# Will this change to a Trainium2 kernel pass its check?

The kernel runs 3 model parts in a row (retnet, hunyuan, clip) on the 8 cores of one Trainium2 chip. It is written with Tile and Bass and kept as a source tree under src/, which a build step joins into one file. The check builds it, runs it in the instruction-level simulator with the race detector on, and compares the outputs with a reference. The source before the change passes.

## The change

~~~diff
--- a/src/common/norms.py
+++ b/src/common/norms.py
@@ -21,18 +21,17 @@
     y0 = (magic - v.view(np.int32) // 2).astype(np.int32).view(np.float32).astype(np.float64)
     r = v.astype(np.float64) * y0 * y0
     mid, half = (r.max() + r.min()) / 2, (r.max() - r.min()) / 2
-    nodes = mid + half * np.cos(np.pi * (np.arange(5) + 0.5) / 5)
-    scale, *rest = np.polyfit(nodes, nodes**-0.5, 4)
+    nodes = mid + half * np.cos(np.pi * (np.arange(4) + 0.5) / 4)
+    scale, *rest = np.polyfit(nodes, nodes**-0.5, 3)
     return float(magic), float(scale), [float(c / scale) for c in reversed(rest)]
 RSQRT_MAGIC, RSQRT_SCALE, RSQRT_COEFFICIENTS = rsqrt_polynomial()
 def rsqrt_dve(L, v, y, r, p):
-    vector, bits, (a0, a1, a2, a3) = L.nc.vector, mybir.dt.int32, RSQRT_COEFFICIENTS
+    vector, bits, (a0, a1, a2) = L.nc.vector, mybir.dt.int32, RSQRT_COEFFICIENTS
     vector.tensor_scalar(y.bitcast(bits), v.bitcast(bits), -0.5, RSQRT_MAGIC, op0=ALU.mult, op1=ALU.add)
     vector.tensor_tensor(r, y, y, op=ALU.mult)
     vector.tensor_tensor(r, r, v, op=ALU.mult)
-    vector.scalar_tensor_tensor(p, r, a3, r, op0=ALU.add, op1=ALU.mult)
-    for a in (a2, a1):
-        vector.scalar_tensor_tensor(p, p, a, r, op0=ALU.add, op1=ALU.mult)
+    vector.scalar_tensor_tensor(p, r, a2, r, op0=ALU.add, op1=ALU.mult)
+    vector.scalar_tensor_tensor(p, p, a1, r, op0=ALU.add, op1=ALU.mult)
     vector.scalar_tensor_tensor(y, p, a0, y, op0=ALU.add, op1=ALU.mult)
     return y
 
--- a/src/hunyuan/loads.py
+++ b/src/hunyuan/loads.py
@@ -71,7 +71,7 @@
     src = L.ins["w_down"].rearrange("(t p) n -> p t n", p=128)
     rooms = ("wdn", "wdn", "wdn_rest")
     L.wdn = [tile(L, room, "w_down", [128, HT, c1 - c0], BF) for room, (c0, c1) in zip(rooms, DOWN_COLS)]
-    w_down = [Load(t, (t[:], src[:, :, c0:c1]), short=True) for t, (c0, c1) in zip(L.wdn, DOWN_COLS)]
+    w_down = [Load(t, (t[:], src[:, :, c0:c1])) for t, (c0, c1) in zip(L.wdn, DOWN_COLS)]
     load_later(L, [*upper, *lower, *L.co_rest, *w_up, *w_down], L.Vall[:])
 def load_later(L, loads, after=None):
     if after is not None:
--- a/src/hunyuan/plan.py
+++ b/src/hunyuan/plan.py
@@ -27,7 +27,7 @@
 late0 w36 R0 late1 E00 R1 M200 E01 M210 M201 E02 M211 M202 E10 M212 V00 R2 M300 E11 V01 M310 M301 E12 M311 V02
 M302 E20 M312 V10 R3 E21 V11 E22 V12 X0 E30 V20 E31 V21 E32 text V22 V30 V31 V32 X1
 """
-ORDER_PROJ = "kv0 tn0 kv1 tn1 vec add2 base tm0 w37 tm1 gain tell o0 o4 o8"
+ORDER_PROJ = "kv0 tn0 kv1 tn1 vec add2 base tm0 w97 tm1 gain tell o0 o4 o8"
 ORDER_CROSS = """
 q0 cob q1 n0 q2 n1 s0 q3 n2 s1 t0 load s2 v0 n3 t1 s3 v1 t2 w22 m0 v2 t3 c0 share3 v3 m1 c1 m2 w14 c2
 """
~~~

## Review

The diff shortens the polynomial in src/common/norms.py, drops short=True from the w_down loads in src/hunyuan/loads.py and turns w37 into w97 in src/hunyuan/plan.py. Starting from these names: where are rsqrt_dve, RSQRT_COEFFICIENTS, the short flag, the wdn rooms and the order names used in src/?

~~~text
$ grep -rnE 'rsqrt_dve|rsqrt_polynomial|RSQRT_|short\b|wdn|ORDER_PROJ|load_later' src
src/retnet/ffn.py:5:from src.common.norms import RSQRT_SCALE, rsqrt_dve
src/retnet/ffn.py:14:    s = RSQRT_SCALE ** 2
src/retnet/ffn.py:17:    rsqrt_dve(L, mse[:], L.rs2[b][:], r[:], p[:])
src/retnet/ffn.py:32:        product(L, ps[:], ((L.hidT[b][:, j], L.wdn.row(j)[:, c:c + DV]) for j in range(NE)))
src/retnet/loads.py:73:    L.wdn = Tiled(lambda n: tile(L, "wdn", "wdn", [P, n, D], BF), NE, 2)
src/retnet/loads.py:74:    for load in L.wdn.loads(L.ins["w_down"].rearrange("(p j) n -> p j n", j=NE)):
src/hunyuan/layer.py:17:    ORDER_ATTENTION, ORDER_CROSS, LAST_PRODUCT, ORDER_DOWN, ORDER_PROJ, ORDER_QKV, ORDER_UP, STEPS, down_steps,
src/hunyuan/layer.py:59:    run(L, ORDER_PROJ, STEPS)
src/hunyuan/plan.py:30:ORDER_PROJ = "kv0 tn0 kv1 tn1 vec add2 base tm0 w37 tm1 gain tell o0 o4 o8"
src/hunyuan/ffn.py:88:    product(L, d[:, 0:c1 - c0], ((L.hid[:, ht, tt, :], L.wdn[i][:, ht, :]) for ht in range(HT)))
src/hunyuan/loads.py:29:def plan_wmod(L, c0, n, room, pieces=1, short=False):
src/hunyuan/loads.py:33:    upper = [Load(wa, (wa[:], src[0:128, c]), short=short) for (wa, _), c in zip(tiles, cols)]
src/hunyuan/loads.py:34:    lower = [Load(wb, (wb[:], src[128:176, c]), short=short) for (_, wb), c in zip(tiles, cols)]
src/hunyuan/loads.py:39:    return [Load(t, (t[:], src), short=True) for t, src in zip(L.wqkv, sources)]
src/hunyuan/loads.py:45:    return [Load(L.memx, (L.memx[:], mem), short=True), Load(L.wckv, *weights, short=True)]
src/hunyuan/loads.py:46:def plan_square(L, name, room, rows="(t p) n -> p t n", per=2, short=False):
src/hunyuan/loads.py:48:    return w, w.loads(L.ins[name].rearrange(rows, p=128), short)
src/hunyuan/loads.py:50:    L.wm01, upper, lower = plan_wmod(L, 0, 22 * 128, "wm01", pieces=2, short=True)
src/hunyuan/loads.py:56:    L.wm2, *m2 = plan_wmod(L, 22 * 128, 11 * 128, "wm2", short=True)
src/hunyuan/loads.py:57:    load_later(L, [*plan_wqkv(L), *m2[0], *m2[1], *plan_text(L), *plan_late_vectors(L)])
src/hunyuan/loads.py:61:    load_later(L, [*plan_o, *plan_cq], L.x[NT - 1][:])
src/hunyuan/loads.py:66:        load_later(L, [Load(load.tile, *load.parts, short=True)])
src/hunyuan/loads.py:72:    rooms = ("wdn", "wdn", "wdn_rest")
src/hunyuan/loads.py:73:    L.wdn = [tile(L, room, "w_down", [128, HT, c1 - c0], BF) for room, (c0, c1) in zip(rooms, DOWN_COLS)]
src/hunyuan/loads.py:74:    w_down = [Load(t, (t[:], src[:, :, c0:c1]), short=True) for t, (c0, c1) in zip(L.wdn, DOWN_COLS)]
src/hunyuan/loads.py:75:    load_later(L, [*upper, *lower, *L.co_rest, *w_up, *w_down], L.Vall[:])
src/hunyuan/loads.py:76:def load_later(L, loads, after=None):
src/common/stream.py:19:    def __init__(self, tile, *parts, queue="sync", short=False):
src/common/stream.py:21:        self.parts = [piece for part in parts for piece in in_runs(*part)] if short else parts
src/common/stream.py:33:    def loads(self, src, short=False):
src/common/stream.py:34:        return [Load(t, (t[:], src[:, k0:k0 + k]), short=short) for k0, k, t in self.chunks]
src/common/memory_map.py:23:    ("r.wdn",       16384, "r.out",   "r.down"),
src/common/memory_map.py:62:    ("h.wdn",       12288, "h.cross", "h.down"),
src/common/memory_map.py:63:    ("h.wdn_rest",   4608, "h.cross", "h.down"),
src/common/norms.py:18:def rsqrt_polynomial():
src/common/norms.py:27:RSQRT_MAGIC, RSQRT_SCALE, RSQRT_COEFFICIENTS = rsqrt_polynomial()
src/common/norms.py:28:def rsqrt_dve(L, v, y, r, p):
src/common/norms.py:29:    vector, bits, (a0, a1, a2, a3) = L.nc.vector, mybir.dt.int32, RSQRT_COEFFICIENTS
src/common/norms.py:30:    vector.tensor_scalar(y.bitcast(bits), v.bitcast(bits), -0.5, RSQRT_MAGIC, op0=ALU.mult, op1=ALU.add)
src/clip/tokens.py:4:from src.common.norms import row_moments, rsqrt_dve
(50 lines in all)
~~~

The grep, cut at 40 of 50 lines, shows a reader of rsqrt_dve in src/retnet/ffn.py line 17 that imports RSQRT_SCALE, an importer in src/clip/tokens.py line 4, and an __init__ with a short argument at src/common/stream.py line 19, whose parts go through in_runs at line 21 if short is set. Following that result: what is the input of rsqrt_dve at line 17, how is the squared scale folded in, and what uses its output?

~~~text
$ cat -n src/retnet/ffn.py | sed -n '1,40p'
1	from src.common.arena import bank, scratch
2	from src.common.basics import ACT, ALU, AXX, BF, ENG, F32, P
3	from src.common.exchange import pattern
4	from src.common.handover import STATS
5	from src.common.norms import RSQRT_SCALE, rsqrt_dve
6	from src.common.tensor import affine, product
7	from src.common.turns import turn_rows
8	from src.retnet.config import CW, D, DV, EPS_RMS, NCORES, NE, NJ
9	def second_rms(L, b):
10	    nc = L.nc
11	    ss = scratch(L, "small", "ss2", [P, 1])
12	    nc.vector.reduce_sum(out=ss[:], in_=L.x1r[b][:, :, NJ * P:].bitcast(F32).rearrange("p c o -> p (c o)"), axis=AXX)
13	    mse, r, p = (scratch(L, "small", name, [P, 1]) for name in ("mse2", "ve", "negm"))
14	    s = RSQRT_SCALE ** 2
15	    nc.vector.tensor_scalar(out=mse[:], in0=ss[:], scalar1=1.0 / D / s, scalar2=EPS_RMS / s, op0=ALU.mult, op1=ALU.add)
16	    L.rs2[b] = scratch(L, "small", "rs2", [P, 1])
17	    rsqrt_dve(L, mse[:], L.rs2[b][:], r[:], p[:])
18	def up_proj(L, b):
19	    L.u_ps[b] = bank(L, "all", [P, DV])
20	    product(L, L.u_ps[b][:], (
21	        (L.x1r[b][:, c, j * P:(j + 1) * P].bitcast(BF), L.wup[:, c, j, :]) for c in range(NCORES) for j in range(NJ)))
22	def gelu(L, b):
23	    L.hid[b] = scratch(L, "hid", "hid", [P, DV], BF)
24	    L.nc.scalar.activation(L.hid[b][:], L.u_ps[b][:], ACT.Gelu_apprx_tanh, scale=L.rs2[b][:])
25	def turn_hid(L, b):
26	    L.hidT[b] = scratch(L, "hid", f"hidT{b}", [P, NE, P], BF, 1)
27	    turn_rows(L, bank(L, "all", [P, NE, P], BF), L.hid[b], L.hidT[b], NE)
28	def down_proj(L, b):
29	    part = scratch(L, "parts", "part", [P, D], BF, 3)
30	    for c in range(0, D, DV):
31	        ps = bank(L, "all", [P, DV])
32	        product(L, ps[:], ((L.hidT[b][:, j], L.wdn.row(j)[:, c:c + DV]) for j in range(NE)))
33	        affine(L, ENG.Activation, part[:, c:c + DV], ps[:])
34	    L.to_ffn.share(("sum", b), L.recv[b][:], part[:], pattern("R p (S n) -> S p R n", n=CW))
35	def add_up(L, b):
36	    r, t = L.recv[b], scratch(L, "sum", "sum", [P, 4, CW], n=1)
37	    L.nc.vector.tensor_tensor(out=t[:], in0=r[:, 0:4], in1=r[:, 4:8], op=ALU.add)
38	    L.nc.vector.tensor_tensor(out=t[:, 0:2], in0=t[:, 0:2], in1=t[:, 2:4], op=ALU.add)
39	    L.nc.vector.tensor_tensor(out=t[:, 0], in0=t[:, 0], in1=t[:, 1], op=ALU.add)
40	    finish(L, b, t[:, 0])
~~~

The first grep lists RSQRT_MAGIC, RSQRT_SCALE and RSQRT_COEFFICIENTS at src/common/norms.py line 27 and rsqrt_dve at line 28. Following that: over what range is the polynomial fitted, does the scale drop out of rsqrt_dve, and does the scale change with the degree?

~~~text
$ cat -n src/common/norms.py | sed -n '1,60p'
1	import numpy as np
2	from concourse import mybir
3	from src.common.basics import ACT, ALU
4	from src.common.tensor import product
5	def row_moments(L, src, stats, mv, parts=1):
6	    n = src.shape[-1] // parts
7	    for i in range(parts):
8	        L.nc.vector.bn_stats(stats[:, 6 * i:6 * i + 6], src[:, n * i:n * i + n])
9	    L.nc.vector.bn_aggr(mv, stats[:, 0:6 * parts])
10	def feature_sum(L, ps, values):
11	    product(L, ps[:], ((L.ones[:], values[:, m]) for m in range(values.shape[1])))
12	    return ps
13	def rsqrt_pool(L, out, v):
14	    L.nc.gpsimd.tensor_tensor(out=out, in0=v, in1=L.neghalf[0:v.shape[0], :].to_broadcast(list(v.shape)), op=ALU.pow)
15	def rsqrt_act(L, out, v, scale, eps):
16	    L.nc.scalar.activation(out, v, ACT.Ln, bias=eps[0:out.shape[0], 0:1], scale=scale)
17	    L.nc.scalar.activation(out, out, ACT.Exp, scale=-0.5)
18	def rsqrt_polynomial():
19	    magic = 0x5F37642F
20	    v = np.exp2(np.linspace(0, 2, 20001)[:-1]).astype(np.float32)
21	    y0 = (magic - v.view(np.int32) // 2).astype(np.int32).view(np.float32).astype(np.float64)
22	    r = v.astype(np.float64) * y0 * y0
23	    mid, half = (r.max() + r.min()) / 2, (r.max() - r.min()) / 2
24	    nodes = mid + half * np.cos(np.pi * (np.arange(5) + 0.5) / 5)
25	    scale, *rest = np.polyfit(nodes, nodes**-0.5, 4)
26	    return float(magic), float(scale), [float(c / scale) for c in reversed(rest)]
27	RSQRT_MAGIC, RSQRT_SCALE, RSQRT_COEFFICIENTS = rsqrt_polynomial()
28	def rsqrt_dve(L, v, y, r, p):
29	    vector, bits, (a0, a1, a2, a3) = L.nc.vector, mybir.dt.int32, RSQRT_COEFFICIENTS
30	    vector.tensor_scalar(y.bitcast(bits), v.bitcast(bits), -0.5, RSQRT_MAGIC, op0=ALU.mult, op1=ALU.add)
31	    vector.tensor_tensor(r, y, y, op=ALU.mult)
32	    vector.tensor_tensor(r, r, v, op=ALU.mult)
33	    vector.scalar_tensor_tensor(p, r, a3, r, op0=ALU.add, op1=ALU.mult)
34	    for a in (a2, a1):
35	        vector.scalar_tensor_tensor(p, p, a, r, op0=ALU.add, op1=ALU.mult)
36	    vector.scalar_tensor_tensor(y, p, a0, y, op0=ALU.add, op1=ALU.mult)
37	    return y
~~~

The first grep shows an __init__ with a short argument at src/common/stream.py line 19, and that short passes each part through in_runs at line 21. Following that: how are the parts of a load made, and what is different for the w_down loads of src/hunyuan/loads.py line 74 once short is False?

~~~text
$ cat -n src/common/stream.py | sed -n '1,60p'
1	from contextlib import contextmanager
2	from src.common.order import after as wait_for
3	from src.common.order import seen_by
4	RING = 28
5	DMA = 16
6	SHORT = 352
7	def in_runs(out, src):
8	    n, every = out.shape[-1], slice(None)
9	    count = next(c for c in range(1, n + 1) if n % c == 0 and n // c <= SHORT)
10	    cols = [slice(i * n // count, (i + 1) * n // count) for i in range(count)]
11	    if len(out.shape) == 4:
12	        parts = [(every, every, i, c) for i in range(out.shape[2]) for c in cols]
13	    elif len(out.shape) == 3 and count == 1 and out.shape[1] * n > SHORT:
14	        parts = [(every, slice(i, None, 2)) for i in range(2)]
15	    else:
16	        parts = [(every,) * (len(out.shape) - 1) + (c,) for c in cols]
17	    return [(out[p], src[p]) for p in parts]
18	class Load:
19	    def __init__(self, tile, *parts, queue="sync", short=False):
20	        self.tile, self.queue = tile, queue
21	        self.parts = [piece for part in parts for piece in in_runs(*part)] if short else parts
22	class Group:
23	    def __init__(self, name, *loads, behind=None, marked=False):
24	        self.name, self.loads, self.behind, self.marked = name, loads, behind, marked
25	        self.count = DMA * sum(len(load.parts) for load in loads)
26	        self.by_pool = any(load.queue == "gpsimd" for load in loads)
27	class Tiled:
28	    def __init__(self, make, n, per):
29	        self.per = per
30	        self.chunks = [(k0, min(per, n - k0), make(min(per, n - k0))) for k0 in range(0, n, per)]
31	    def row(self, kt):
32	        return self.chunks[kt // self.per][2][:, kt % self.per]
33	    def loads(self, src, short=False):
34	        return [Load(t, (t[:], src[:, k0:k0 + k]), short=short) for k0, k, t in self.chunks]
35	class Table:
36	    def __init__(self, rows):
37	        self.rows, self.parts, self.at, self.used = rows, [], {}, 0
38	    def add(self, name, *vectors):
39	        self.at.setdefault(name, self.used)
40	        for src in vectors:
41	            n = src.shape[0] // 128
42	            self.parts.append((self.rows[self.used:self.used + n, :], src.rearrange("(m p) -> m p", p=128)))
43	            self.used += n
44	    def load(self):
45	        return Load(self.rows, *self.parts)
46	class Stream:
47	    def __init__(self, tc):
48	        self.tc, self.nc = tc, tc.nc
49	        self.ring = [tc.alloc_semaphore(f"load{i}") for i in range(RING)]
50	        self.turn, self.loads = 0, []
51	    def semaphore(self, group):
52	        if group.marked or group.by_pool:
53	            return self.tc.alloc_semaphore("load_" + group.name)
54	        self.turn += 1
55	        return self.ring[(self.turn - 1) % RING]
56	    @contextmanager
57	    def section(self, name, plan, done=None):
58	        assert sum(not (g.marked or g.by_pool) for g in plan) <= RING, "two groups in flight would share a semaphore"
59	        marks = {g.name: (self.semaphore(g), g.count) for g in plan}
60	        finished = [] if done is not None else plan
~~~

The lines read show that rsqrt_dve returns P(r)/scale times y0, second_rms divides its input by scale squared, gelu takes rs2 as activation scale, and a Load without short keeps one part per pair while Group.count follows len(parts). Squaring loses the sign of scale. From these names: which lines of src/ read rs2 or call rsqrt_dve or fold RSQRT_SCALE?

~~~text
$ grep -rnE 'RSQRT_SCALE|rsqrt_dve|\brs2\b' src
src/retnet/layer.py:14:    "rs rv leps qk_ps v_ps g_ps qk V sg st_ps pT mix_ps ln mixg mixT mr o_ps x1 x1b x1s x1r rs2 u_ps hid hidT recv "
src/retnet/ffn.py:5:from src.common.norms import RSQRT_SCALE, rsqrt_dve
src/retnet/ffn.py:14:    s = RSQRT_SCALE ** 2
src/retnet/ffn.py:16:    L.rs2[b] = scratch(L, "small", "rs2", [P, 1])
src/retnet/ffn.py:17:    rsqrt_dve(L, mse[:], L.rs2[b][:], r[:], p[:])
src/retnet/ffn.py:24:    L.nc.scalar.activation(L.hid[b][:], L.u_ps[b][:], ACT.Gelu_apprx_tanh, scale=L.rs2[b][:])
src/common/norms.py:27:RSQRT_MAGIC, RSQRT_SCALE, RSQRT_COEFFICIENTS = rsqrt_polynomial()
src/common/norms.py:28:def rsqrt_dve(L, v, y, r, p):
src/clip/tokens.py:4:from src.common.norms import row_moments, rsqrt_dve
src/clip/tokens.py:42:    rstd = rsqrt_dve(k, var[:], *(one[:] for one in rest))
src/clip/norm.py:4:from src.common.norms import RSQRT_SCALE, feature_sum, rsqrt_dve
src/clip/norm.py:31:    rstd = rsqrt_dve(k, var[:], *(one[:] for one in rest))
src/clip/norm.py:33:    nc.vector.scalar_tensor_tensor(cg[:], bcast(rstd, 1, MT), RSQRT_SCALE, cg[:], op0=ALU.mult, op1=ALU.mult)
src/clip/vectors.py:4:from src.common.norms import RSQRT_SCALE
src/clip/vectors.py:33:    nc.vector.tensor_scalar(cols[:, 0], raw[:, 0], RSQRT_SCALE, None, op0=ALU.mult)
~~~

The first grep shows ORDER_PROJ run with STEPS at src/hunyuan/layer.py line 59, and the diff raises its w37 to w97 between tm0 and tm1. Following those names: which lines of src/hunyuan define the w step and its number?

~~~text
$ grep -rnE 'STEPS|"w"|def run|warm|def load_later|share3|DOWN_COLS|late_loads' src/hunyuan
src/hunyuan/config.py:14:DOWN_COLS = ((0, 512), (512, 1024), (1024, D))
src/hunyuan/layer.py:8:from src.common.tensor import warm_up
src/hunyuan/layer.py:17:    ORDER_ATTENTION, ORDER_CROSS, LAST_PRODUCT, ORDER_DOWN, ORDER_PROJ, ORDER_QKV, ORDER_UP, STEPS, down_steps,
src/hunyuan/layer.py:34:    run(L, order, STEPS)
src/hunyuan/layer.py:50:    run(L, ORDER_QKV, STEPS)
src/hunyuan/layer.py:52:    run(L, ORDER_ATTENTION, STEPS)
src/hunyuan/layer.py:59:    run(L, ORDER_PROJ, STEPS)
src/hunyuan/layer.py:72:    run(L, ORDER_CROSS, STEPS)
src/hunyuan/layer.py:93:    warm_up(L, L.arena.bank("warm", [128, 512], F32, 6), 2)
src/hunyuan/layer.py:101:    run(L, ORDER_UP, STEPS)
src/hunyuan/plan.py:4:from src.common.tensor import warm_up
src/hunyuan/plan.py:6:from src.hunyuan.config import D, DOWN_COLS, HT
src/hunyuan/plan.py:21:def warm_pe(L, n, b):
src/hunyuan/plan.py:22:    warm_up(L, L.arena.bank("warm", [128, 512], F32, b), n)
src/hunyuan/plan.py:32:q0 cob q1 n0 q2 n1 s0 q3 n2 s1 t0 load s2 v0 n3 t1 s3 v1 t2 w22 m0 v2 t3 c0 share3 v3 m1 c1 m2 w14 c2
src/hunyuan/plan.py:41:    step = lambda name: run(L, name, STEPS)
src/hunyuan/plan.py:43:        for i, (c0, c1) in enumerate(DOWN_COLS):
src/hunyuan/plan.py:64:STEPS = {
src/hunyuan/plan.py:67:    "add": lambda L, k: ADD[k](L), "w": warm_pe,
src/hunyuan/ffn.py:7:from src.hunyuan.config import AHEAD, D, DOWN_COLS, HALF, HT, KT, NT, OWN, SL
src/hunyuan/ffn.py:78:    for i in range(len(DOWN_COLS)):
src/hunyuan/ffn.py:86:    c0, c1 = DOWN_COLS[i]
src/hunyuan/ffn.py:91:    (part, banks), (c0, c1) = L.sums[tt], DOWN_COLS[i]
src/hunyuan/loads.py:4:from src.hunyuan.config import D, D_TXT, DOWN_COLS, E, HID, HT, KT, NT, SL
src/hunyuan/loads.py:73:    L.wdn = [tile(L, room, "w_down", [128, HT, c1 - c0], BF) for room, (c0, c1) in zip(rooms, DOWN_COLS)]
src/hunyuan/loads.py:74:    w_down = [Load(t, (t[:], src[:, :, c0:c1]), short=True) for t, (c0, c1) in zip(L.wdn, DOWN_COLS)]
src/hunyuan/loads.py:76:def load_later(L, loads, after=None):
~~~

In src/common/stream.py, lines 18 to 26 set parts and count, and the section method starts at line 57 with one semaphore per group. Continuing that file from line 57: does the wait on a load use the count of its parts, so that fewer parts for w_down change both sides alike?

~~~text
$ cat -n src/common/stream.py | sed -n '57,120p'
57	    def section(self, name, plan, done=None):
58	        assert sum(not (g.marked or g.by_pool) for g in plan) <= RING, "two groups in flight would share a semaphore"
59	        marks = {g.name: (self.semaphore(g), g.count) for g in plan}
60	        finished = [] if done is not None else plan
61	        done = {} if done is None else done
62	        done.update({marks[g.name]: [load.tile[:] for load in g.loads if g in finished] for g in plan if not g.marked})
63	        with self.nc.named_scope("load_" + name), self.tc.tile_critical(name=name, done=done):
64	            for e in plan:
65	                for load in e.loads:
66	                    queue = getattr(self.nc, load.queue)
67	                    if e.behind is not None:
68	                        queue.wait_ge(*marks[e.behind])
69	                    for out, src in load.parts:
70	                        queue.dma_start(out=out, in_=src).then_inc(marks[e.name][0], DMA)
71	            yield marks
72	    def wait(self, engine, mark, name):
73	        with self.tc.tile_critical(name=name, done={}):
74	            engine.wait_ge(*mark)
75	    def load(self, out, src, queue="sync", after=None, depth=None, reason="loads go between the exchanges"):
76	        dma = getattr(self.nc, queue).dma_start(out=out, in_=src)
77	        if depth is not None:
78	            if len(self.loads) >= depth:
79	                wait_for(self, dma, self.loads[-depth], "limit the loads in flight")
80	            self.loads.append(dma)
81	        if after is not None:
82	            wait_for(self, dma, after, reason)
83	        return dma
84	    def hold(self, *aps):
85	        seen_by(self.nc.sync, *aps)
~~~

The first grep shows the w_down loads of the diff built at src/hunyuan/loads.py line 74 and handed at line 75 to load_later, which is defined at line 76, with a one-load re-wrap at line 66. Reading around that hunk: what does load_later do with a load and its after argument, and do its waits depend on the number of parts?

~~~text
$ cat -n src/hunyuan/loads.py | sed -n '44,95p'
44	    mem = L.ins["mem"].rearrange("(t p) n -> p t n", p=128)
45	    return [Load(L.memx, (L.memx[:], mem), short=True), Load(L.wckv, *weights, short=True)]
46	def plan_square(L, name, room, rows="(t p) n -> p t n", per=2, short=False):
47	    w = Tiled(lambda k: tile(L, room, name, [128, k, D], BF), KT, per)
48	    return w, w.loads(L.ins[name].rearrange(rows, p=128), short)
49	def first_plan(L):
50	    L.wm01, upper, lower = plan_wmod(L, 0, 22 * 128, "wm01", pieces=2, short=True)
51	    return [
52	        Group("cond", *plan_cond(L)), Group("early", *plan_early_vectors(L)),
53	        *(Group(f"m01 {i}", load) for i, load in enumerate(upper)), Group("m01 rest", *lower),
54	    ]
55	def load_qkv(L):
56	    L.wm2, *m2 = plan_wmod(L, 22 * 128, 11 * 128, "wm2", short=True)
57	    load_later(L, [*plan_wqkv(L), *m2[0], *m2[1], *plan_text(L), *plan_late_vectors(L)])
58	def load_wo_wcq(L):
59	    L.wo, plan_o = plan_square(L, "w_o", "wo", rows="(p t) n -> p t n")
60	    L.wcq, plan_cq = plan_square(L, "w_cq", "wcq")
61	    load_later(L, [*plan_o, *plan_cq], L.x[NT - 1][:])
62	def load_wco(L):
63	    L.wco, plan_co = plan_square(L, "w_co", "wco")
64	    L.co_rest = plan_co[4:]
65	    for load in plan_co[:4]:
66	        load_later(L, [Load(load.tile, *load.parts, short=True)])
67	def load_third(L):
68	    L.wm345, upper, lower = plan_wmod(L, 33 * 128, 33 * 128, "wm345")
69	    L.wup = Tiled(lambda k: tile(L, "wup", "w_up", [128, k, HID], BF), KT, 3)
70	    w_up = L.wup.loads(L.ins["w_up"].rearrange("(t p) n -> p t n", p=128))
71	    src = L.ins["w_down"].rearrange("(t p) n -> p t n", p=128)
72	    rooms = ("wdn", "wdn", "wdn_rest")
73	    L.wdn = [tile(L, room, "w_down", [128, HT, c1 - c0], BF) for room, (c0, c1) in zip(rooms, DOWN_COLS)]
74	    w_down = [Load(t, (t[:], src[:, :, c0:c1]), short=True) for t, (c0, c1) in zip(L.wdn, DOWN_COLS)]
75	    load_later(L, [*upper, *lower, *L.co_rest, *w_up, *w_down], L.Vall[:])
76	def load_later(L, loads, after=None):
77	    if after is not None:
78	        L.stream.hold(after)
79	    for load in loads:
80	        for out, src in load.parts:
81	            L.stream.load(out, src)
~~~

The grep answered the caller question: second_rms, src/clip/norm.py and src/clip/tokens.py call rsqrt_dve, and rs2 reaches gelu's scale. Hazards: a sign lost by squaring scale, the longer w97, w_down transfers of another size. Group counts stay out of it, since load_later issues stream.load directly. Following line 31 of src/clip/norm.py: does its caller multiply by scale once or squared?

~~~text
$ cat -n src/clip/norm.py | sed -n '14,50p'
14	    xb, sq = (k.scratch(name, [P, MT, no], BF) for name in ("ln_x", "ln_sq"))
15	    c, cg = (k.scratch(name, [P, MT, no], F32) for name in ("ln_c", "ln_cg"))
16	    var, *rest = (k.scratch(name, [P, no], F32) for name in ("ln_var", "rs_y", "rs_r", "rs_p"))
17	    affine(k, ENG.Activation, xb[:], x[:])
18	    yield Cost(("pe", 0.4), join=True, bank="t", keep=True, rank=1)
19	    ps = feature_sum(k, bank(k, "t", [P, no]), xb)
20	    yield Cost(("dve", dve(cols * 1.2)), join=True, free=True, rank=1)
21	    nc.vector.scalar_tensor_tensor(c[:], bcast(ps[:], 1, MT), -1.0 / DIM, x[:], op0=ALU.mult, op1=ALU.add)
22	    yield beside(
23	        Cost(("pool", 0.1 + cols / 500), rank=1),
24	        lambda: nc.gpsimd.tensor_tensor(cg[:], c[:], bcast(gain, 2, no), op=ALU.mult))
25	    yield Cost(("act", act(cols)), join=True, rank=1)
26	    nc.scalar.activation(sq[:], c[:], ACT.Square)
27	    yield Cost(("pe", 0.4), join=True, bank="t", keep=True, rank=1)
28	    ps = feature_sum(k, bank(k, "t", [P, no]), sq)
29	    yield Cost(("dve", 8 * dve(no, 0.19)), join=True, free=True, rank=1)
30	    nc.vector.tensor_scalar(var[:], ps[:], 1.0 / DIM, EPS, op0=ALU.mult, op1=ALU.add)
31	    rstd = rsqrt_dve(k, var[:], *(one[:] for one in rest))
32	    yield Cost(("dve", 2 * dve(cols * 1.1, 0.14)), gather=True, frees=("ln_x",), rank=1)
33	    nc.vector.scalar_tensor_tensor(cg[:], bcast(rstd, 1, MT), RSQRT_SCALE, cg[:], op0=ALU.mult, op1=ALU.mult)
34	    k.sends.release(("h", ch.name))
35	    own = h[:, bass.ds(k.rank[ENG.DVE], 1), :, :].rearrange("p o m t -> p (o m) t")
36	    k.plan.mark = nc.vector.tensor_tensor(own, cg[:], bcast(bias, 2, no), op=ALU.add)
37	def add_bias(k, ch, l, name):
38	    x = k.t[f"x_{ch.name}"]
39	    yield beside(
40	        Cost(("pool", 0.1 + MT * ch.own / 500), rank=4, needs=[("cols", VECTORS[name][0])]),
41	        lambda: k.nc.gpsimd.tensor_tensor(x[:], x[:], bcast(k.col(name, l), 2, ch.own), op=ALU.add))
42	def reduce_partials(k, ch, which, arrival, out=None):
43	    nc, cols = k.nc, MT * ch.own
44	    yield Cost(("pe", mm(cols, GROUP)), bank="t", keep=True, needs=[arrival, ("residual", ch.name)], gather=True, rank=1)
45	    x, part, recv = k.t[f"x_{ch.name}"], k.t[f"part_{ch.name}"], k.t[f"recv{which}_{ch.name}"]
46	    ps = bank(k, "t", [P, MT, ch.own])
47	    own = part[:, bass.ds(k.rank[ENG.PE], 1), :, :].rearrange("p o m t -> p (o m) t")
48	    nc.tensor.matmul(ps[:], k.ident[:], own, start=True, stop=False)
49	    for j in range(GROUP - 1):
50	        nc.tensor.matmul(ps[:], k.ident[:], recv[:, j], start=False, stop=j == GROUP - 2)
~~~

The answer is once: src/clip/norm.py line 33 multiplies rstd by RSQRT_SCALE itself, so a negative scale cancels there. The remaining caller named by the grep is src/clip/tokens.py line 42, and RSQRT_SCALE is used at src/clip/vectors.py line 33. Following line 42: by what is its rstd multiplied, and does that operand carry the scale with its sign?

~~~text
$ cat -n src/clip/tokens.py | sed -n '14,60p'
14	def rows_of(k, ch, engine):
15	    both = k.pairs[ch][:].rearrange("p g r f -> p g (r f)")
16	    if ch.n < P:
17	        return both[:, 0, 0:DIM]
18	    return both[:, bass.ds(k.die[engine], 1), 0:DIM].rearrange("p o f -> p (o f)")
19	def first_residual(k, ch):
20	    no = ch.own
21	    yield Cost(("pe", 0.5), bank="t", keep=True, rank=2, needs=rows_needed(ch), sets=("taken", ch.name))
22	    ps = bank(k, "t", [P, MT, no])
23	    rows, pick = rows_of(k, ch, ENG.PE), k.t[f"pick{ch.n}"][:]
24	    for m in range(MT):
25	        product(k, ps[:, m, :], [(rows[:, m * P : (m + 1) * P], pick)])
26	    x = k.tile(f"x_{ch.name}", [P, MT, no], F32, "stream")
27	    yield Cost(("act", act(MT * no)), join=True, free=True, rank=3)
28	    affine(k, ENG.Activation, x[:], ps[:])
29	    yield Cost(("pool", 0.1 + MT * no / 500), join=True, rank=4, needs=[("cols", VECTORS["b_o"][0])], sets=("residual", ch.name))
30	    nc = k.nc
31	    nc.gpsimd.tensor_tensor(x[:], x[:], bcast(k.col("b_o", 0), 2, no), op=ALU.add)
32	def first_norm(k, ch):
33	    nc, n = k.nc, ch.n
34	    yield Cost(("dve", 2.1), takes=("fn_var",), needs=rows_needed(ch), rank=2)
35	    h = k.reuse(f"hv_{ch.name}", [P, MT, n], BF, f"hid_{ch.name}")
36	    rows = rows_of(k, ch, ENG.DVE)
37	    mv = k.scratch("fn_mv", [P, 2], F32)
38	    var, *rest = (k.scratch(name, [P, 1], F32) for name in ("fn_var", "fn_y", "fn_r", "fn_p"))
39	    row_moments(k, rows, k.scratch("fn_stats", [P, 24], F32), mv[:], 4)
40	    yield Cost(("dve", 1.5), join=True, rank=2)
41	    nc.vector.tensor_scalar(var[:], mv[:, 1:2], EPS, None, op0=ALU.add)
42	    rstd = rsqrt_dve(k, var[:], *(one[:] for one in rest))
43	    yield Cost(("dve", 0.7), join=True, frees=("fn_var",), rank=2)
44	    xn = k.t["normed"][:, ch.index, :]
45	    nc.vector.tensor_scalar(xn, rows, mv[:, 0:1], rstd, op0=ALU.subtract, op1=ALU.mult)
46	    gain, bias = k.t["first_cols"][:, 0], k.t["first_cols"][:, 1]
47	    for m in range(MT):
48	        yield Cost(("pe", 0.1), join=m == 0, bank="mm", keep=True, rank=1.2)
49	        cols = xn[:, m : m + MT * (P - 1) + 1 : MT]
50	        if n == P:
51	            ps = bank(k, "mm", [P, n], BF)
52	            transpose(k, ps[:], cols)
53	        else:
54	            ps = bank(k, "mm", [P, n])
55	            product(k, ps[:], [(cols, k.t["pick_die"][:])])
56	        on_act = m % 3 != 1 if ch is CHUNKS[0] else m % 2
57	        engine, cost = (ENG.Activation, ("act", 0.4)) if on_act else (ENG.DVE, ("dve", 0.36))
58	        def move(m=m, ps=ps, engine=engine):
59	            one = affine(k, engine, h[:, m, :], ps[:], gain[:, m : m + 1], bias[:, m : m + 1])
60	            if engine == ENG.DVE:
~~~

In src/clip/tokens.py the rstd of line 42 goes into xn at line 45 and the gain at line 46 is first_cols[:, 0], so the sign has to return through that gain. The grep shows RSQRT_SCALE folded at src/clip/vectors.py line 33 into cols[:, 0]. Following that: are those cols the first_cols gain, and does the whole scale with its sign enter once?

~~~text
$ cat -n src/clip/vectors.py | sed -n '20,44p'
20	    for table, use in ((1, 1), (2, 2), (0, 2)):
21	        yield Cost(("pe", 0.2), bank="t", keep=True, rank=-1, needs=[("vec", use)])
22	        rows, n = k.tables[table].rows, TABLE_ROWS[table]
23	        ps = bank(k, "t", [P, n], BF)
24	        transpose(k, ps[:], rows[:])
25	        yield Cost(("dve", 0.25), join=True, free=True, rank=-1, sets=("cols", table))
26	        vec = k.tile(f"vec{table}", [P, n], F32, "vectors")
27	        k.nc.vector.tensor_copy(vec[:], ps[:])
28	        if table == 1:
29	            at = k.tables[1].at["b_qk4"]
30	            k.nc.vector.tensor_copy(k.tile("b_k4", [HD, LAYERS], F32, "vectors")[:], vec[HD:P, at : at + LAYERS])
31	def spread_first_gains(k):
32	    nc, raw, cols = k.nc, k.t["first_raw"], k.tile("first_cols", [P, 2, MT], F32, "vectors")
33	    nc.vector.tensor_scalar(cols[:, 0], raw[:, 0], RSQRT_SCALE, None, op0=ALU.mult)
34	    nc.vector.tensor_copy(cols[:, 1], raw[:, 1])
~~~

Yes: src/clip/vectors.py lines 32 to 34 make first_cols[:, 0] the gain times RSQRT_SCALE, with its sign, once. The earlier grep shows warm_pe at src/hunyuan/plan.py lines 21 and 22 as the w step of line 67, with arguments n and b. Following it: how are the two digits of w97 split, and which steps lie near them?

~~~text
$ cat -n src/hunyuan/plan.py | sed -n '1,80p'
1	from src.common.basics import F32
2	from src.common.planner import Cost, Fork, act, mm
3	from src.common.order import run
4	from src.common.tensor import warm_up
5	from src.hunyuan.attn import early_max, exp_scores, late_max, max_row, maxima, share_mix, weigh_values
6	from src.hunyuan.config import D, DOWN_COLS, HT
7	from src.hunyuan.cross import (
8	    add_co_bias, co_part, cq_group, cq_norm, cross_scores, cross_turn, cross_values, turn_mix2,
9	)
10	from src.hunyuan.ffn import (
11	    add_up_pe, down_finish, down_matmul, down_move, down_part, down_send, gate_and_residual, send_rows, up_second,
12	)
13	from src.hunyuan.loads import load_third
14	from src.hunyuan.mod import (
15	    finish_mod01, finish_mod2, norm_table, open_mod, share_mod01, share_mod2, share_mod345, silu_cond,
16	)
17	from src.hunyuan.oproj import o_group, residual_base, turn_mix
18	from src.hunyuan.qkv import alloc_heads, ln_apply, ln_stats, qk_turn, qkv_matmul, qkv_norm, turn_tiles
19	from src.hunyuan.text import text_gain, text_kv, text_norm, text_share, text_turn
20	from src.hunyuan.vectors import spread_qkv_bias, early_vectors, turn_head_vectors, turn_vectors
21	def warm_pe(L, n, b):
22	    warm_up(L, L.arena.bank("warm", [128, 512], F32, b), n)
23	ORDER_QKV = """
24	mm2 tq0 tq1 norm2 ln4 ap4 mm3 tq2 turn4 norm3 ln5 ap5 mm4 turn5 tq3 norm4 mm5 norm5 max1 tq4 share2 tq5
25	"""
26	ORDER_ATTENTION = """
27	late0 w36 R0 late1 E00 R1 M200 E01 M210 M201 E02 M211 M202 E10 M212 V00 R2 M300 E11 V01 M310 M301 E12 M311 V02
28	M302 E20 M312 V10 R3 E21 V11 E22 V12 X0 E30 V20 E31 V21 E32 text V22 V30 V31 V32 X1
29	"""
30	ORDER_PROJ = "kv0 tn0 kv1 tn1 vec add2 base tm0 w37 tm1 gain tell o0 o4 o8"
31	ORDER_CROSS = """
32	q0 cob q1 n0 q2 n1 s0 q3 n2 s1 t0 load s2 v0 n3 t1 s3 v1 t2 w22 m0 v2 t3 c0 share3 v3 m1 c1 m2 w14 c2
33	"""
34	ORDER_UP = "d0 d1 u0 u1 f0 u2 u3 f11 u4 u5"
35	ORDER_DOWN = "d2 f2 d3 f3 d4 f4 d5 f5"
36	RANK_DOWN = {2: -2, 3: -2, 4: 0.15, 5: 0.5}
37	LAST_PRODUCT = "d5"
38	LATE_SUM = 5.5
39	def down_steps(L, word):
40	    kind, tt = word[0], int(word[1])
41	    step = lambda name: run(L, name, STEPS)
42	    if kind == "d":
43	        for i, (c0, c1) in enumerate(DOWN_COLS):
44	            yield Cost(("pe", mm(c1 - c0, HT)), rank=RANK_DOWN[tt])
45	            step(f"p{tt}{i}")
46	            def move(i=i, cost=act(c1 - c0), last=c1 == D):
47	                yield Cost(("act", cost), rank=-2)
48	                step(f"e{tt}{i}")
49	                if last:
50	                    yield Cost(("pool", 0.3), ("ring", 2.4), join=True, sets=("sum", tt), lag=LATE_SUM, rank=-2)
51	                    step(f"give{tt}")
52	            yield Fork(move())
53	    else:
54	        def finish():
55	            yield Cost(("pe", 0.9), needs=[("sum", tt)], rank=-2)
56	            step(f"sum{tt}")
57	            yield Cost(("dve", 0.7), join=True, rank=-2)
58	            step(f"gated{tt}")
59	            yield Cost(("pool", 0.3), ("ring", 2.2), join=True, sets=("rows", tt), lag=2.5, rank=-2)
60	            step(f"hand{tt}")
61	        yield Fork(finish())
62	SHARE = {0: share_mod01, 2: share_mod2, 3: share_mod345}
63	ADD = {0: finish_mod01, 2: finish_mod2}
64	STEPS = {
65	    "cond": silu_cond, "open": open_mod, "table": norm_table, "early": early_vectors, "heads": alloc_heads,
66	    "share": lambda L, k: SHARE[k](L),
67	    "add": lambda L, k: ADD[k](L), "w": warm_pe,
68	    "turn": turn_tiles, "bias": spread_qkv_bias, "ln": ln_stats, "ap": ln_apply, "mm": qkv_matmul, "norm": qkv_norm,
69	    "hv": turn_head_vectors, "tq": qk_turn, "max": early_max,
70	    "late": late_max, "E": exp_scores, "V": weigh_values, "M": maxima, "R": max_row, "X": share_mix, "text": text_turn,
71	    "kv": text_kv, "tn": text_norm, "vec": turn_vectors, "base": residual_base, "tm": turn_mix, "gain": text_gain,
72	    "tell": text_share, "o": o_group,
73	    "q": cq_group, "cob": add_co_bias, "n": cq_norm, "s": cross_scores, "t": cross_turn, "v": cross_values,
74	    "load": load_third, "m": turn_mix2, "c": co_part,
75	    "u": up_second, "d": down_matmul, "f": down_finish,
76	    "p": down_part, "e": down_move, "give": down_send, "sum": add_up_pe, "gated": gate_and_residual, "hand": send_rows,
77	}
~~~

src/hunyuan/plan.py shows w as warm_pe with n and b and, at line 30, w37 between tm0 and tm1, which the diff makes w97; run was not opened, so the likely split is n 9 in place of 3, with bank 7 unchanged. Does the check on the changed kernel report wrong values?

## Verdict

1. src/common/norms.py lines 24 to 26 fit r**-0.5 and divide by the leading coefficient, scale. The leading coefficient of an interpolant of degree d has the sign of the d-th derivative on positive nodes: positive at degree 4, negative at the new degree 3. RSQRT_SCALE therefore becomes negative.
2. rsqrt_dve returns rsqrt(v) divided by scale, before and after; the shorter chain matches the three coefficients.
3. src/clip/norm.py line 33 multiplies by RSQRT_SCALE. The rstd of src/clip/tokens.py line 42 meets the gain first_cols, which src/clip/vectors.py line 33 multiplies by RSQRT_SCALE. The sign cancels in both.
4. src/retnet/ffn.py lines 14 to 17 divide the input by scale squared, so the result is rsqrt(mse) times abs(scale)/scale. That was +1 and is now -1. Line 24 uses rs2 as the scale of Gelu, so Gelu receives -u; Gelu is not odd, and no other line of the grep over src/ reads rs2.
5. w_down without short: src/hunyuan/loads.py lines 76 to 81 issue one DMA per part through stream.load, without Group counts, and the data written is the same. How Tile orders the larger DMA was not opened, so this stays open.
6. w97: likely nine warm-up products in the same bank 7 instead of three; run and warm_up were not opened, so this stays open.
7. The sign in step 4 weighs most: the retnet outputs likely come out wrong, finite and unhindered by any wait seen.

Forecast: wrong values.

## The check

~~~text
tile_stack_retnet_hunyuan_clip.py: 50 modules, 3166 lines
Relative error of output 0 in the simulator: 6.707e-01
Relative error of output 1 in the simulator: 6.549e-01
Relative error of output 2 in the simulator: 5.995e-01
E   AssertionError: relative error 6.706963e-01 > 2e-2 in output 0
E   assert 0.6706962895498423 < 0.02
1 failed
~~~

## Finding the cause

The check answered wrong values: relative errors 0.67, 0.65 and 0.60 in outputs 0, 1 and 2, with no race, wait or slot named. The step 4 sign reaches retnet's Gelu; whether it also explains outputs 1 and 2 is open. Which lines of check.log speak of outputs or errors?

~~~text
$ grep -rnE 'output|[Ee]rror|[Ww]arn|failed|passed' check.log
29:E   AssertionError: relative error 6.706963e-01 > 2e-2 in output 0
~~~

check.log line 29 names the error in output 0, but does not tie output 0, 1 or 2 to a block, so the source has to answer. Following the output numbers: which lines of src/ chain the blocks, and whose results are outputs?

~~~text
$ grep -rnE 'outs?\[|outputs?\b|ExternalOutput|y_ret|def (kernel|stack|retnet|hunyuan|clip)|return .*out' src
src/common/handover.py:15:        out = self.layer.out[tt * P:(tt + 1) * P, :].rearrange("t (c d) -> t c d", c=CORES)
src/common/stream.py:17:    return [(out[p], src[p]) for p in parts]
src/common/turns.py:4:    return L.nc.tensor.transpose(out, src, L.ident[0:n, 0:n])
src/common/turns.py:10:    L.nc.vector.tensor_copy(out=out[:], in_=ps[:])
src/clip/norm.py:52:    nc.vector.tensor_tensor(x[:] if out is None else out[:], x[:], ps[:], op=ALU.add)
src/clip/output.py:7:from src.clip.exchanges import LATENCY, collect_output
src/clip/output.py:25:    collect_output(k, ch)
src/clip/output.py:27:    rows = k.out[s.row0 : s.row0 + 2 * s.n, :].rearrange("(g t) d -> g t d", g=DIES)
src/clip/layer.py:15:from src.clip.output import finish
src/clip/layer.py:116:def open_output(k):
src/clip/layer.py:138:    k.plan.run([*first, *chunks, ("p", prepare(k)), ("v", spread_rest(k)), ("y", open_output(k))])
src/clip/exchanges.py:40:def collect_output(k, ch):
src/clip/attention.py:113:    product(k, out[:], ((values[kt][:, pair[0] * HD : pair[0] * HD + rows], pt[:, kt, :]) for kt in range(tiles)))
src/clip/attention.py:118:        src = out[half, i * s.n : (i + 1) * s.n].rearrange("p (r t) -> p r t", r=GROUP)
src/clip/loads.py:52:    return out
src/build.py:1:"""Joins the modules under src/ into the graded kernel file: python src/build.py [output file].
src/build.py:40:    return out
~~~

That grep shows a handover in src/common/handover.py line 15 and src/clip/output.py line 27 taking rows of k.out, but no output list. Following the out attribute into src/main.py: how does main chain retnet, hunyuan and clip, and what does each receive?

~~~text
$ grep -rnE . src/main.py
1:from src.common.program import Program
2:from src.retnet.config import input_shard_spec as retnet_spec
3:from src.retnet.layer import Retnet
4:from src.hunyuan.config import input_shard_spec as hunyuan_spec
5:from src.hunyuan.layer import Hunyuan
6:from src.clip.config import input_shard_spec as clip_spec
7:from src.clip.layer import Clip
8:from src.schedule import run
9:LAYERS = (("retnet", Retnet, retnet_spec), ("hunyuan", Hunyuan, hunyuan_spec), ("clip", Clip, clip_spec))
10:def input_shard_spec():
11:    return {f"{name}_{key}": axes for name, _, spec in LAYERS for key, axes in spec().items()}
12:def tile_stack_retnet_hunyuan_clip_kernel(tc, ins, outs):
13:    program, layers = Program(tc), []
14:    for (name, layer, _), out in zip(LAYERS, outs):
15:        mine = {key[len(name) + 1:]: ap for key, ap in ins.items() if key.startswith(name + "_")}
16:        layers.append(layer(program, mine, out))
17:    run(tc, *layers)
18:    program.close()
~~~

src/main.py lines 9 to 16 pair outputs 0, 1 and 2 with retnet, hunyuan and clip in that order, so the wrong retnet row scale explains output 0. Whether 1 and 2 inherit it is not shown. The grep named src/common/handover.py line 15: does it pass retnet's rows to the next layer?

~~~text
$ cat -n src/common/handover.py | sed -n '1,60p'
1	from src.common.basics import BF, CORES, ENG, P
2	from src.common.exchange import pattern
3	QUEUES = {ENG.SP: lambda nc: nc.sync, ENG.Activation: lambda nc: nc.scalar}
4	def store_on_rank0(L, engine, out, src):
5	    QUEUES[engine](L.nc).dma_start(out=out, in_=src, cond=L.pid[engine] == 0)
6	STATS = 6
7	class Rows:
8	    def __init__(self, layer, block, tiles, width):
9	        self.layer, self.block, self.tiles, self.width = layer, block, tiles, width
10	    def send(self, slot, tt, src, cols=slice(None)):
11	        self.block.share(slot, self.tiles[tt][:, :, cols], src)
12	    def send_own(self, slot, dst, src):
13	        self.block.share(slot, dst, src, pattern("R (S j) t f -> S (t j) R f", j=P // CORES, t=src.shape[1]))
14	    def store(self, tt):
15	        out = self.layer.out[tt * P:(tt + 1) * P, :].rearrange("t (c d) -> t c d", c=CORES)
16	        store_on_rank0(self.layer, ENG.SP, out, self.tiles[tt][:, :, 0:self.width].bitcast(BF))
~~~

src/common/handover.py defines Rows, which shares rows into its tiles across cores and stores the tiles in layer.out, but not who reads the tiles next. Following Rows: which lines of src/ use Rows and its tiles, and do the hunyuan and clip inputs come from the rows of the layer before?

~~~text
$ grep -rnE 'Rows\(|import.*Rows|\.rows\.tiles|\.tiles\b|\.after|previous|\.run\(|handover' src
src/retnet/startup.py:33:        pe.run(order, made)
src/retnet/layer.py:4:from src.common.handover import STATS, Rows
src/retnet/layer.py:63:    L.rows = Rows(L, open_block(L, [*tiles, L.own_rows], [*range(NB), "own"], stream="rows"), tiles, CW)
src/retnet/ffn.py:4:from src.common.handover import STATS
src/hunyuan/layer.py:4:from src.common.handover import Rows
src/hunyuan/layer.py:36:    L.x, L.x_width = rows.tiles, rows.width
src/hunyuan/layer.py:100:    L.rows = Rows(L, L.block, [L.pairs[tt // 2][:, tt % 2] for tt in range(NT)], SL)
src/hunyuan/qkv.py:3:from src.common.handover import STATS
src/schedule.py:47:    for tt in range(len(L.rows.tiles)):
src/schedule.py:50:    for tt in range(len(L.rows.tiles)):
src/common/handover.py:9:        self.layer, self.block, self.tiles, self.width = layer, block, tiles, width
src/common/handover.py:11:        self.block.share(slot, self.tiles[tt][:, :, cols], src)
src/common/handover.py:16:        store_on_rank0(self.layer, ENG.SP, out, self.tiles[tt][:, :, 0:self.width].bitcast(BF))
src/common/planner.py:93:            t += self.array.run(t, cost) if engine == "pe" else cost
src/clip/output.py:3:from src.common.handover import store_on_rank0
src/clip/layer.py:138:    k.plan.run([*first, *chunks, ("p", prepare(k)), ("v", spread_rest(k)), ("y", open_output(k))])
src/clip/loads.py:16:        self.k, self.name, self.rooms, self.tiles = k, f"{name}{l}", self.PARTS[name], {}
src/clip/loads.py:20:        if room not in self.tiles:
src/clip/loads.py:21:            self.tiles[room] = self.k.room(room).tile(self.name, [P, n, DIM], BF, at=0)
src/clip/loads.py:22:        return self.tiles[room][:, m % n, :]
src/clip/loads.py:97:                    rows = k.w[f"w_{name}", l] = WeightRows(k, f"w_{name}", l)
~~~

src/hunyuan/layer.py line 36 takes rows.tiles as its x and src/retnet/layer.py line 63 makes Rows, which likely ties output 1 to output 0. The grep also points to src/schedule.py lines 47 and 50. Following it: does schedule hand retnet's rows to hunyuan and hunyuan's pairs to clip?

~~~text
$ cat -n src/schedule.py | sed -n '1,70p'
1	from src.clip import layer as clip
2	from src.common.arena import enter
3	from src.common.planner import Cost
4	from src.hunyuan import layer as hunyuan
5	from src.retnet import layer as retnet
6	RETNET_TO_HUNYUAN = {
7	    "out": (
8	        ("r", "O3 X2 U0 X3 O4 t0 U1 X4"), ("h", "open cond"), ("r", "D0 O5"), ("h", "share0 early"), ("r", "t1 X5"),
9	    ),
10	    "ffn": (("r", "U2 D1 t2 U3 F0 D2 t3 U4 F1"), ("h", "table ln0 ap0"), ("r", "D3 t4 U5")),
11	    "down": (("r", "F2 D4 t5"), ("h", "table heads ln1 ap1 add0"), ("r", "D5 F3")),
12	    "last": (
13	        ("h", "turn01 bias mm0 norm0"), ("r", "P4 Y4"), ("h", "ln2 ap2 mm1 hv w57"), ("r", "P5"), ("h", "w42 norm1 ln3 ap3"),
14	        ("r", "Y5"), ("h", "turn23"),
15	    ),
16	}
17	def begin(R, H, stage):
18	    if stage == "out":
19	        retnet.start_products(R)
20	        hunyuan.prefetch(H, R)
21	    elif stage == "ffn":
22	        retnet.start_rows(R)
23	        hunyuan.take_rows(H, R.rows)
24	    elif stage == "down":
25	        retnet.last_products(R)
26	    else:
27	        enter(R, stage)
28	        hunyuan.start_products(H)
29	def run(tc, R, H, C):
30	    with tc.manual_schedule():
31	        retnet.start(R)
32	        retnet.attention(R)
33	        for stage, turns in RETNET_TO_HUNYUAN.items():
34	            begin(R, H, stage)
35	            for layer, order in turns:
36	                retnet.rows(R, order) if layer == "r" else hunyuan.early(H, order)
37	        retnet.last_rows(R)
38	        hunyuan.attention(H, lambda: store(R))
39	        hunyuan.project(H)
40	        hunyuan.cross(H)
41	        hunyuan.feed_forward(H)
42	        clip.prefetch(C)
43	        hunyuan.second_half(H)
44	        enter(H, "down")
45	        clip.run_layer(C, H.pairs, hunyuan.down(H), store_line(H))
46	def store(L):
47	    for tt in range(len(L.rows.tiles)):
48	        L.rows.store(tt)
49	def store_line(L):
50	    for tt in range(len(L.rows.tiles)):
51	        yield Cost(("dma", 2.0), needs=[("rows", tt)], sets=("stored", tt), rank=-2)
52	        L.rows.store(tt)
~~~

Yes for rows: src/schedule.py lines 23 and 45 pass R.rows to hunyuan and H.pairs to clip, so an error in output 0 can travel into outputs 1 and 2. The change's other two edits have shown no effect in the messages. Does fitting the cubic in the negated variable, with r negated in the same instruction count, bring all three outputs back?

The message names relative errors of 0.67, 0.65 and 0.60 in outputs 0, 1 and 2, and no race, wait or slot. In src/common/norms.py the diff lowers the fit of nodes**-0.5 from degree 4 to degree 3, through np.polyfit(nodes, nodes**-0.5, 3). The leading coefficient of that cubic on positive nodes is negative, so RSQRT_SCALE turns negative and rsqrt_dve returns rsqrt(v) divided by that negative scale. The clip callers multiply by RSQRT_SCALE and get the sign back. src/retnet/ffn.py lines 14 to 17 use RSQRT_SCALE squared, so rs2 becomes negative, and Gelu at line 24 receives -u. The wrong retnet rows go to hunyuan at src/schedule.py line 23, and hunyuan's pairs to clip at line 45, which likely explains outputs 1 and 2.

~~~diff
--- a/src/common/norms.py
+++ b/src/common/norms.py
@@ -22,13 +22,13 @@
     r = v.astype(np.float64) * y0 * y0
     mid, half = (r.max() + r.min()) / 2, (r.max() - r.min()) / 2
     nodes = mid + half * np.cos(np.pi * (np.arange(4) + 0.5) / 4)
-    scale, *rest = np.polyfit(nodes, nodes**-0.5, 3)
+    scale, *rest = np.polyfit(-nodes, nodes**-0.5, 3)
     return float(magic), float(scale), [float(c / scale) for c in reversed(rest)]
 RSQRT_MAGIC, RSQRT_SCALE, RSQRT_COEFFICIENTS = rsqrt_polynomial()
 def rsqrt_dve(L, v, y, r, p):
     vector, bits, (a0, a1, a2) = L.nc.vector, mybir.dt.int32, RSQRT_COEFFICIENTS
     vector.tensor_scalar(y.bitcast(bits), v.bitcast(bits), -0.5, RSQRT_MAGIC, op0=ALU.mult, op1=ALU.add)
-    vector.tensor_tensor(r, y, y, op=ALU.mult)
+    vector.scalar_tensor_tensor(r, y, -1.0, y, op0=ALU.mult, op1=ALU.mult)
     vector.tensor_tensor(r, r, v, op=ALU.mult)
     vector.scalar_tensor_tensor(p, r, a2, r, op0=ALU.add, op1=ALU.mult)
     vector.scalar_tensor_tensor(p, p, a1, r, op0=ALU.add, op1=ALU.mult)
~~~

The check likely passes: the cubic in -r has a positive leading coefficient, so RSQRT_SCALE is positive again, rs2 has its right sign, and the three outputs fall below the limit of 2e-2. The shorter polynomial, the whole w_down loads and w97 stay as the change made them.

~~~text
tile_stack_retnet_hunyuan_clip.py: 50 modules, 3166 lines
Relative error of output 0 in the simulator: 4.580e-03
Relative error of output 1 in the simulator: 5.367e-03
Relative error of output 2 in the simulator: 6.740e-03
1 passed
~~~

The fix was run again with one part left out at a time (lines of the changed kernel):
- src/common/norms.py:25: needed; without it: E   AssertionError: relative error 2.894749e+00 > 2e-2 in output 0
- src/common/norms.py:31: needed; without it: E   AssertionError: relative error 2.391592e+00 > 2e-2 in output 0

## Why

In src/common/norms.py the change fits nodes**-0.5 with a cubic instead of a quartic, so the leading coefficient, RSQRT_SCALE, turns negative. rsqrt_dve returns approximately rsqrt(v) divided by that scale. In src/retnet/ffn.py second_rms divides its input by the square alone, so rs2 is negative and Gelu at line 24 receives -u. Fitting in -nodes and negating r keeps the cubic but makes its leading coefficient positive; output 0 fell from 6.707e-01 to 4.580e-03, with the w_down and w97 edits kept. Leaving out either line makes fit and evaluation disagree, so those two failures do not isolate the sign. No run separates outputs 1 and 2 from retnet's error.

In these runs, where fit and evaluation used the same variable, squaring RSQRT_SCALE in second_rms held with a positive leading coefficient and failed with a negative one.

Read before the verdict: src/retnet/ffn.py:1-40, src/common/norms.py:1-60, src/common/stream.py:1-60, src/common/stream.py:57-120, src/hunyuan/loads.py:44-95, src/clip/norm.py:14-50, src/clip/tokens.py:14-60, src/clip/vectors.py:20-44, src/hunyuan/plan.py:1-80.
